# Will this change to a Trainium2 kernel pass its check?

The kernel runs 3 model parts in a row (whispd, granmoe, helium) on the 8 cores of one Trainium2 chip. It is written with Tile and Bass and kept as a source tree under src/, which a build step joins into one file. The check builds it, runs it in the instruction-level simulator with the race detector on, and compares the outputs with a reference. The source before the change passes.

## The change

~~~diff
--- a/src/granmoe/loads.py
+++ b/src/granmoe/loads.py
@@ -5,9 +5,8 @@
     rows = [(k.t.moe_gain_in[:, s : s + n], gain[f : f + 128 * n].rearrange("(p c) -> p c", c=n)) for s, f, n in BLOCKS]
     return rows + [(k.t.gates[:], k.ins["granmoe_gates"][:, :])]
 GATES = {
-    (0, "wg"): [("kv.in1", 8)],
-    (0, "wd"): [(f"heads2.{g}", 4) for g in range(4)],
-    (1, "wd"): [(f"y0.{r}", 2) for r in range(6)],
+    (1, "wg"): [*((f"heads2.{g}", 4) for g in range(4)), ("heads2.left", 16)],
+    (2, "wg"): [(f"y0.{r}", 2) for r in range(6)],
 }
 def weights(k):
     out = []
--- a/src/schedule.py
+++ b/src/schedule.py
@@ -8,72 +8,72 @@
 from src.helium import tokens as helium_tokens
 from src.whispd import cross_attn, cross_kv, cross_q, handover, loads, mlp, norms, out_proj, qkv, self_attn
 def emit(k):
-    every = loads.weights(k) + granmoe_loads.weights(k) + helium_loads.weights(k)
+    first, second = loads.weights(k)
+    every = first + second + granmoe_loads.weights(k) + helium_loads.weights(k)
     index = {load.name: i for i, load in enumerate(every)}
-    enter(k, every)
+    enter(k, every, len(first))
     whispd(k, index)
     granmoe(k, index)
     helium(k, index)
     settle(k)
-def enter(k, every):
+def enter(k, every, n):
     vectors.fetch(k, k.act, "gain", loads.group(k, "gain"))
     stream.issue(k, every[:1], 0)
+    vectors.fetch(k, k.sp, "kv", loads.group(k, "kv"))
+    stream.issue(k, every[1:n], 1)
     vectors.fetch(k, k.sp, "qkv", loads.group(k, "qkv"))
-    stream.issue(k, every[1:], 1)
+    stream.issue(k, every[n:], n)
     tables.logs(k)
     k.locate()
     consts.emit(k)
     exchange.meet(k)
-    for name in ("kv", "cross", "mlp"):
+    for name in ("cross", "mlp"):
         vectors.fetch(k, k.pool, name, loads.group(k, name))
     vectors.fetch(k, k.pool, "granmoe", granmoe_loads.vectors(k))
     vectors.fetch(k, k.pool, "helium", helium_loads.vectors(k))
+def source_tile(k, i, index):
+    cross_kv.keys(k, i, index)
+    cross_kv.values(k, i, index)
+    if i < cross_kv.OWN - 1:
+        cross_kv.turned(k, i + 1, index)
+        cross_kv.lifted(k, i + 1)
 def whispd(k, index):
     t = k.t
     k.pe.wait_ge(k.sem("consts.pool"), 1)
-    warm.spin(k, 46)
-    qkv.seed(k)
+    warm.spin(k, 36)
     norms.enter(k, index)
-    qkv.emit(k, index)
     cross_kv.turned(k, 0, index)
     cross_kv.lifted(k, 0)
+    source_tile(k, 0, index)
+    norms.turn_in(k)
+    cross_kv.copies(k, 0)
+    for i in (1, 2, 3):
+        source_tile(k, i, index)
+        cross_kv.copies(k, i)
+    cross_kv.piece(k, 0)
+    qkv.seed(k)
+    qkv.emit(k, index)
     self_attn.scores(k)
     self_attn.maxima(k)
-    cross_kv.keys(k, 0, index)
+    cross_kv.keys(k, 4, index)
     self_attn.shift(k)
-    cross_kv.values(k, 0, index)
+    cross_kv.values(k, 4, index)
     self_attn.mix(k)
-    cross_kv.turned(k, 1, index)
-    cross_kv.lifted(k, 1)
+    cross_kv.turned(k, 5, index)
     self_attn.turned(k)
     out_proj.gather(k, "heads", t.mix_t, t.mix_all, ("self.dve", 5))
-    cross_kv.copies(k, 0)
-    out_proj.seed_x(k, index)
-    for i in (1, 2):
-        cross_kv.keys(k, i, index)
-        cross_kv.values(k, i, index)
-        cross_kv.copies(k, i)
-        cross_kv.turned(k, i + 1, index)
-        cross_kv.lifted(k, i + 1)
-    cross_kv.turned(k, 4, index)
-    cross_kv.lifted(k, 4)
-    norms.other_gains(k)
-    cross_q.seed(k)
-    out_proj.project(k, "heads", index, "wo", t.mix_all)
-    for i in (3, 4):
-        cross_kv.keys(k, i, index)
-        cross_kv.values(k, i, index)
-    norms.before_cross(k)
-    cross_kv.copies(k, 3)
-    cross_kv.piece(k, 0)
-    cross_kv.turned(k, 5, index)
-    cross_q.emit(k, index)
     cross_kv.lifted(k, 5)
     cross_kv.copies(k, 4)
-    cross_kv.keys(k, 5, index)
-    cross_kv.values(k, 5, index)
-    cross_kv.copies(k, 5, by_act=True)
+    out_proj.seed_x(k, index)
+    source_tile(k, 5, index)
+    cross_kv.copies(k, 5)
     cross_kv.piece(k, 1)
+    cross_q.seed(k)
+    warm.spin(k, 16)
+    norms.other_gains(k)
+    out_proj.project(k, "heads", index, "wo", t.mix_all)
+    norms.before_cross(k)
+    cross_q.emit(k, index)
     out_proj.seed_bias(k)
     cross_attn.emit(k)
     cross_attn.finish(k)
--- a/src/whispd/cross_kv.py
+++ b/src/whispd/cross_kv.py
@@ -20,9 +20,7 @@
     t, ps, mem_t = k.t, k.ps[5 + i % 2], k.t.mem_t[:, i % 2]
     if i == 0:
         need(k, k.pe, index, "wck.0")
-        wait(k, k.pe, ("qkv.dve", 2), ("vec.kv", 48))
-    if i == 1:
-        wait(k, k.pe, ("self.dve", 4))
+        wait(k, k.pe, ("vec.kv", 32), ("consts.dve", 2))
     wait(k, k.pe, ("kv.out", max(3 * i - 3, 0)), ("kv.mem_t", i + 1))
     for n, (out, cols) in enumerate(pair_and_third(ps, 128)):
         row(k.pe, out, t.rows[0:1, B_CK + cols.start : B_CK + cols.stop], t.ones[0:1, 0:128], opens=n == 0)
--- a/src/whispd/cross_q.py
+++ b/src/whispd/cross_q.py
@@ -5,7 +5,7 @@
 from src.whispd.config import B_CQ, E
 from src.whispd.qkv import pair_and_third
 def seed(k):
-    wait(k, k.pe, ("vec.cross", 48))
+    wait(k, k.pe, ("vec.cross", 64), ("self.dve", 5))
     for i, (out, cols) in enumerate(pair_and_third(k.ps[4], 96)):
         row(k.pe, out, k.t.rows[0:1, B_CQ + cols.start : B_CQ + cols.stop], k.t.ones[0:1, 0:96], opens=i == 0)
 def emit(k, index):
--- a/src/whispd/loads.py
+++ b/src/whispd/loads.py
@@ -11,8 +11,8 @@
 GROUPS = {
     "gain": ("g_a", "b_a"),
     "qkv": ("b_q", "b_k", "b_v"),
-    "kv": ("b_ck", "b_cv", "b_o"),
-    "cross": ("g_c", "b_c", "b_cq"),
+    "kv": ("b_ck", "b_cv"),
+    "cross": ("b_o", "g_c", "b_c", "b_cq"),
     "mlp": ("b_co", "g_m", "b_m", "b_up", "b_down"),
 }
 def group(k, name):
@@ -24,19 +24,22 @@
     mem = k.ins["whispd_mem"].rearrange("(i p) d -> p i d", p=128)
     down = k.ins["whispd_w_down"].rearrange("(m p) n -> p m n", p=128)
     mem = [Load(f"mem.{i}", k.t.mem[:, 3 * i : 3 * i + 3, :], mem[:, 3 * i : 3 * i + 3, :]) for i in range(2)]
-    return [
+    first = [
         Load("x", k.t.x[:], k.ins["whispd_x"].rearrange("(p r) d -> r p d", p=2)),
-        *_rows(k, "wq", "w_q"),
-        *_rows(k, "wk", "w_k"),
-        *_rows(k, "wv", "w_v"),
         mem[0],
         *_rows(k, "wck", "w_ck"),
         *_rows(k, "wcv", "w_cv"),
         mem[1],
+    ]
+    heads = (*((f"heads.{g}", 4) for g in range(4)), ("heads.left", 16))
+    return first, [
+        *_rows(k, "wq", "w_q"),
+        *_rows(k, "wk", "w_k"),
+        *_rows(k, "wv", "w_v"),
         *_rows(k, "wo", "w_o", 2),
         *_rows(k, "wcq", "w_cq"),
-        *_rows(k, "wco", "w_co", 2),
-        *_rows(k, "wup", "w_up", 2, tuple((f"heads.{g}", 4) for g in range(4))),
+        *_rows(k, "wco", "w_co", 2, heads),
+        *_rows(k, "wup", "w_up", 2),
         *[Load(f"wdown.{i}", k.t.wdown[:, 3 * i : 3 * i + 3, :], down[:, 3 * i : 3 * i + 3, :]) for i in range(2)],
     ]
 
--- a/src/whispd/norms.py
+++ b/src/whispd/norms.py
@@ -15,10 +15,12 @@
     k.dve.tensor_copy(out=t.gains[:, 0:12], in_=t.gains_in[:, 0:12]).then_inc(k.sem("gains.dve"), 1)
     k.dve.wait_ge(k.sem("gains.dve"), 1)
     k.act.wait_ge(k.sem("gains.dve"), 1)
+def turn_in(k):
+    t = k.t
     ready = [[("ln_a.dve", 8 + 2 * i), ("consts.pool", 1)] for i in range(2)]
     prenorm.transposed(k, "ln_a", 2, _of(k, c.GAIN_A), _of(k, c.BIAS_A), 2, t.h_t, ready)
 def other_gains(k):
-    wait(k, k.dve, ("vec.cross", 48), ("vec.mlp", 80))
+    wait(k, k.dve, ("vec.cross", 64), ("vec.mlp", 80))
     k.dve.tensor_copy(out=k.t.gains[:, 12:36], in_=k.t.gains_in[:, 12:36]).then_inc(k.sem("gains.dve"), 1)
     k.dve.wait_ge(k.sem("gains.dve"), 2)
     k.act.wait_ge(k.sem("gains.dve"), 2)
--- a/src/whispd/out_proj.py
+++ b/src/whispd/out_proj.py
@@ -7,7 +7,7 @@
 HALVES = ((0, 0, 512), (1, 512, 768))
 def seed_x(k, index):
     need(k, k.pe, index, "x")
-    wait(k, k.pe, ("vec.kv", 48))
+    wait(k, k.pe, ("vec.cross", 64))
     x = k.t.x[:].rearrange("q p d -> q (p d)")
     for bank, lo, hi in HALVES:
         out = k.ps[bank][0:ROWS, 0 : hi - lo]
--- a/src/whispd/qkv.py
+++ b/src/whispd/qkv.py
@@ -1,33 +1,29 @@
 from src.common.kinds import ds
 from src.common.matmul import chain, row
 from src.common.order import wait
-from src.common.prenorm import ORDER, ready
 from src.common.stream import need
 from src.whispd.config import B_K, B_Q, B_V, E, ROWS
 def pair_and_third(bank, n):
     return ((bank[:, 0:n], slice(0, 2 * E)), (bank[0:E, n : 2 * n], slice(2 * E, 3 * E)))
 def seed(k):
     t, ps = k.t, k.ps
-    wait(k, k.pe, ("vec.qkv", 48), ("consts.dve", 2))
-    for bank, first in ((4, B_Q), (5, B_K)):
+    wait(k, k.pe, ("vec.qkv", 48), ("consts.dve", 2), ("ln_a.lo", 3), ("ln_a.hi", 3))
+    for bank, first in ((4, B_Q), (2, B_K)):
         for i, (out, cols) in enumerate(pair_and_third(ps[bank], 192)):
             row(k.pe, out, t.rows[0:1, first + cols.start : first + cols.stop], t.ones[0:1, 0:192], opens=i == 0)
     for j in range(2):
-        row(k.pe, ps[6][0:ROWS, j * 192 : j * 192 + 192], t.ones[0:1, 0:96], t.rows[0:1, B_V : B_V + 192], opens=j == 0)
+        row(k.pe, ps[3][0:ROWS, j * 192 : j * 192 + 192], t.ones[0:1, 0:96], t.rows[0:1, B_V : B_V + 192], opens=j == 0)
 def emit(k, index):
     t, ps, pe = k.t, k.ps, k.pe
     done = k.sem("qkv.pe")
-    for bank, name in ((4, "wq"), (5, "wk")):
+    for bank, name in ((4, "wq"), (2, "wk")):
         need(k, pe, index, name + ".0")
         for out, cols in pair_and_third(ps[bank], 192):
-            for c in ORDER:
-                if bank == 4 and cols.start == 0:
-                    ready(k, pe, "ln_a", c)
-                last = chain(pe, out, [(getattr(t, name)[:, c, cols], t.h_t[:, c, :])])
+            last = chain(pe, out, [(getattr(t, name)[:, c, cols], t.h_t[:, c, :]) for c in range(6)])
         last.then_inc(done, 1)
     need(k, pe, index, "wv.0")
     for j in range(2):
-        last = chain(pe, ps[6][0:ROWS, j * 192 : j * 192 + 192], [(t.h_t[:, c, j * 96 : j * 96 + 96], t.wv[:, c, :]) for c in range(6)])
+        last = chain(pe, ps[3][0:ROWS, j * 192 : j * 192 + 192], [(t.h_t[:, c, j * 96 : j * 96 + 96], t.wv[:, c, :]) for c in range(6)])
     last.then_inc(done, 1)
     copies(k)
 def copies(k):
@@ -38,8 +34,8 @@
     k.act.copy(out=t.queries[0:E, 0:3:2, :], in_=both[:, :, mine]).then_inc(act, 1)
     k.act.copy(out=t.queries[0:E, 1, :], in_=ps[4][E : 2 * E, mine]).then_inc(act, 1)
     k.dve.wait_ge(k.sem("qkv.pe"), 2)
-    k.dve.tensor_copy(out=t.keys[0:E, 0:3:2, :], in_=ps[5][0:E, 0:384].rearrange("e (h r) -> e h r", h=2)).then_inc(dve, 1)
-    k.dve.tensor_copy(out=t.keys[0:E, 1, :], in_=ps[5][E : 2 * E, 0:192]).then_inc(dve, 1)
+    k.dve.tensor_copy(out=t.keys[0:E, 0:3:2, :], in_=ps[2][0:E, 0:384].rearrange("e (h r) -> e h r", h=2)).then_inc(dve, 1)
+    k.dve.tensor_copy(out=t.keys[0:E, 1, :], in_=ps[2][E : 2 * E, 0:192]).then_inc(dve, 1)
     k.act.wait_ge(k.sem("qkv.pe"), 3)
-    k.act.copy(out=t.values[:, :, :, 0:E], in_=ps[6][0:ROWS, 0:384].rearrange("r (j h e) -> r j h e", j=2, h=3)).then_inc(act, 1)
+    k.act.copy(out=t.values[:, :, :, 0:E], in_=ps[3][0:ROWS, 0:384].rearrange("r (j h e) -> r j h e", j=2, h=3)).then_inc(act, 1)
 
--- a/src/whispd/self_attn.py
+++ b/src/whispd/self_attn.py
@@ -4,12 +4,12 @@
 from src.common.order import wait
 from src.common.transpose import turn
 from src.whispd.config import E, HEADS, ROWS, SCALE, WIDE
-SHIFTED = (4, 3)
+SHIFTED = (4, 2)
 def scores(k):
     t, ps, pe = k.t, k.ps, k.pe
     ident = t.ident[0:ROWS, 0:ROWS]
     wait(k, pe, ("consts.pool", 5), ("qkv.act", 2), ("qkv.dve", 2))
-    for bank, heads in ((2, (0, 1)), (3, (2,))):
+    for bank, heads in ((4, (0, 1)), (2, (2,))):
         n = len(heads)
         wide = t.mask[:, ds(k.at.pe_mask, 192)].rearrange("q (o r) -> q o r", o=1).broadcast_to([ROWS, n, 192])
         chain(pe, ps[bank][0:ROWS, 0 : n * 192].rearrange("q (h r) -> q h r", h=n), [(ident, wide)], opens=True)
@@ -20,15 +20,15 @@
     t, ps, pe = k.t, k.ps, k.pe
     done, dve = k.sem("self.pe"), k.sem("self.dve")
     k.dve.wait_ge(done, 1)
-    softmax.negated_max(k.dve, t.neg[:, 0:2], ps[2][0:ROWS, 0:384].rearrange("q (h r) -> q h r", h=2)).then_inc(dve, 1)
+    softmax.negated_max(k.dve, t.neg[:, 0:2], ps[4][0:ROWS, 0:384].rearrange("q (h r) -> q h r", h=2)).then_inc(dve, 1)
     k.dve.wait_ge(done, 2)
-    softmax.negated_max(k.dve, t.neg[:, 2:3], ps[3][0:ROWS, 0:192]).then_inc(dve, 1)
+    softmax.negated_max(k.dve, t.neg[:, 2:3], ps[2][0:ROWS, 0:192]).then_inc(dve, 1)
     wait(k, pe, ("qkv.act", 3), ("self.dve", 2))
     for h in range(HEADS):
-        last = softmax.max_row(pe, ps[6][E : E + 1, h * 96 : h * 96 + 96], t.neg[:, h : h + 1], t.ident)
+        last = softmax.max_row(pe, ps[3][E : E + 1, h * 96 : h * 96 + 96], t.neg[:, h : h + 1], t.ident)
     last.then_inc(done, 1)
     k.act.wait_ge(done, 3)
-    k.act.copy(out=t.queries[E : E + 1], in_=ps[6][E : E + 1, 0:288].rearrange("e (h q) -> e h q", h=3)).then_inc(k.sem("self.act"), 1)
+    k.act.copy(out=t.queries[E : E + 1], in_=ps[3][E : E + 1, 0:288].rearrange("e (h q) -> e h q", h=3)).then_inc(k.sem("self.act"), 1)
 def shift(k):
     t, ps, pe = k.t, k.ps, k.pe
     done = k.sem("self.pe")
@@ -50,15 +50,15 @@
     for j in range(2):
         wait(k, pe, ("self.act", 2 + j))
         for h in range(HEADS):
-            last = chain(pe, ps[6][0:ROWS, h * WIDE : h * WIDE + WIDE], [(t.probs[:, j, h * 96 : h * 96 + 96], t.values[:, j, h, :])], opens=j == 0 and h == 0)
+            last = chain(pe, ps[3][0:ROWS, h * WIDE : h * WIDE + WIDE], [(t.probs[:, j, h * 96 : h * 96 + 96], t.values[:, j, h, :])], opens=j == 0 and h == 0)
     last.then_inc(done, 1)
     k.dve.wait_ge(done, 6)
-    mixed = ps[6][0:ROWS, 0 : HEADS * WIDE].rearrange("q (h e) -> q h e", h=HEADS)
+    mixed = ps[3][0:ROWS, 0 : HEADS * WIDE].rearrange("q (h e) -> q h e", h=HEADS)
     softmax.divide(k.dve, t.mixed[:].rearrange("q (h e) -> q h e", h=HEADS), mixed, t.inverse[:], k.sem("self.dve"), 2)
 def turned(k):
     t, done = k.t, k.sem("self.pe")
     wait(k, k.pe, ("self.dve", 4))
-    turn(k.pe, [(k.pb[2][0:32, j * 96 : j * 96 + 96], t.mixed[:, j:192:6]) for j in range(6)], t.ident).then_inc(done, 1)
+    turn(k.pe, [(k.pb[4][0:32, j * 96 : j * 96 + 96], t.mixed[:, j:192:6]) for j in range(6)], t.ident).then_inc(done, 1)
     k.dve.wait_ge(done, 7)
-    k.dve.tensor_copy(out=t.mix_t[:], in_=k.pb[2][0:32, 0:576]).then_inc(k.sem("self.dve"), 1)
+    k.dve.tensor_copy(out=t.mix_t[:], in_=k.pb[4][0:32, 0:576]).then_inc(k.sem("self.dve"), 1)
 
~~~

## Review

The diff moves the cross key/value work of tiles 0 to 3 ahead of qkv, so cross_kv.turned, lifted, keys, values and copies now run on banks and semaphores in a new order. Which banks, waits and increments does src/whispd/cross_kv.py use, and which of them assumed that qkv ran before?

~~~text
$ cat -n src/whispd/cross_kv.py | sed -n '1,80p'
1	from src.common import exchange
2	from src.common.matmul import chain, row
3	from src.common.order import wait
4	from src.common.stream import need
5	from src.common.transpose import turn
6	from src.whispd.config import B_CK, B_CV, E, HEADS
7	from src.whispd.qkv import pair_and_third
8	OWN = 6
9	PIECES = ((0, 4), (4, 6))
10	def turned(k, i, index):
11	    t = k.t
12	    need(k, k.pe, index, f"mem.{i // 3}")
13	    wait(k, k.pe, ("kv.mem_t", i))
14	    turn(k.pe, [(k.pb[7][:, c * 128 : c * 128 + 128], t.mem[:, i, c:768:6]) for c in range(6)], t.ident).then_inc(k.sem("kv.turned"), 1)
15	def lifted(k, i):
16	    t = k.t
17	    wait(k, k.act, ("kv.turned", i + 1), ("kv.pe", max(i - 1, 0)))
18	    k.act.copy(out=t.mem_t[:, i % 2], in_=k.pb[7][:, 0:768].rearrange("p (c r) -> p c r", c=6)).then_inc(k.sem("kv.mem_t"), 1)
19	def keys(k, i, index):
20	    t, ps, mem_t = k.t, k.ps[5 + i % 2], k.t.mem_t[:, i % 2]
21	    if i == 0:
22	        need(k, k.pe, index, "wck.0")
23	        wait(k, k.pe, ("qkv.dve", 2), ("vec.kv", 48))
24	    if i == 1:
25	        wait(k, k.pe, ("self.dve", 4))
26	    wait(k, k.pe, ("kv.out", max(3 * i - 3, 0)), ("kv.mem_t", i + 1))
27	    for n, (out, cols) in enumerate(pair_and_third(ps, 128)):
28	        row(k.pe, out, t.rows[0:1, B_CK + cols.start : B_CK + cols.stop], t.ones[0:1, 0:128], opens=n == 0)
29	        chain(k.pe, out, [(t.wck[:, c, cols], mem_t[:, c, :]) for c in range(6)])
30	def values(k, i, index):
31	    t, ps, mem_t = k.t, k.ps[5 + i % 2], k.t.mem_t[:, i % 2]
32	    if i == 0:
33	        need(k, k.pe, index, "wcv.0")
34	    row(k.pe, ps[:, 256:448], t.ones[0:1, 0:128], t.rows[0:1, B_CV : B_CV + 192])
35	    chain(k.pe, ps[:, 256:448], [(mem_t[:, c, :], t.wcv[:, c, :]) for c in range(6)]).then_inc(k.sem("kv.pe"), 1)
36	def copies(k, i, by_act=False):
37	    t, ps, out = k.t, k.ps[5 + i % 2], k.sem("kv.out")
38	    engine, copy = (k.act, k.act.copy) if by_act else (k.dve, k.dve.tensor_copy)
39	    wait(k, engine, ("kv.pe", i + 1), ("kv.out", 3 * i))
40	    copy(out=t.keys_c[0:E, i, 0:3:2, :], in_=ps[0:E, 0:256].rearrange("e (h r) -> e h r", h=2)).then_inc(out, 1)
41	    copy(out=t.keys_c[0:E, i, 1, :], in_=ps[E : 2 * E, 0:128]).then_inc(out, 1)
42	    copy(out=t.values_c[:, i, :, 0:E], in_=ps[:, 256:448].rearrange("r (h e) -> r h e", h=HEADS)).then_inc(out, 1)
43	def piece(k, n):
44	    t, (lo, hi) = k.t, PIECES[n]
45	    wait(k, k.pool, ("kv.out", 3 * hi))
46	    flat = lambda ap: ap.rearrange("p i h e -> p (i h e)")
47	    exchange.across_halves(k, f"kv.in{n}", [
48	        (flat(t.keys_c[0:E, OWN + lo : OWN + hi]), flat(t.keys_c[0:E, lo:hi])),
49	        (flat(t.values_c[:, OWN + lo : OWN + hi]), flat(t.values_c[:, lo:hi])),
50	    ])
~~~

cross_kv.py lines 19-35 put keys and values on banks 5 and 6, with waits kv.out 3*i-3 and kv.mem_t i+1, and the qkv.dve and self.dve guards fall at tiles 0 and 1. From the diff's tiles mem_t, mem, h_t and wq, and from keys_c: where are the tiles and weight tiles placed?

~~~text
$ grep -rnE 'mem_t|h_t\b|keys_c|"wq"|"wck"|"wcv"|heads2\.left|heads\.left|"mem"|kv\.in1|\.left' src
src/schedule.py:125:    sent = {"meet": 16, "heads": 16, "kv.in0": 8, "kv.in1": 8, "heads2": 16, "slices": 16, "x2_in": 16, "x2": 16, "y1_in": 16, "mix_h": 16, "y1": 8}
src/schedule.py:126:    exchange.left(k, k.pool, *sent.items())
src/schedule.py:127:    exchange.left_by_some(k, "y0", 16, handover.READERS)
src/schedule.py:128:    exchange.left_by_some(k, "y0_rest", 8, handover.OTHERS)
src/schedule.py:130:    exchange.left(k, k.pool, ("y2", 8))
src/common/consts.py:22:    for step, out in enumerate((t.keys[64:65], t.keys_c[64:65]), 3):
src/common/exchange.py:5:    k.pool.remote_sem_update_broadcast(k.sem("meet"), k.sem("meet.left"), replica_group_size=8)
src/common/exchange.py:7:    return k.pool.remote_dma_broadcast_einops(out, src, k.sem(name), k.sem(name + ".left"), repeat=pattern, sizes=sizes or None)
src/common/exchange.py:9:    return k.pool.remote_dma_broadcast_einops(out, src, k.sem(name), k.sem(name + ".left"), rearrange=pattern, sizes=sizes or None)
src/common/exchange.py:16:        k.pool.remote_dma_fused(sends, local_sem=k.sem(name + ".left"))
src/common/exchange.py:20:        k.pool.remote_dma_fused(sends, local_sem=k.sem(name + ".left"))
src/common/exchange.py:25:            k.pool.remote_dma_fused(sends, local_sem=k.sem(name + ".left"))
src/common/exchange.py:30:            k.pool.remote_dma_fused(sends, local_sem=k.sem(name + ".left"))
src/common/exchange.py:38:        engine.wait_ge(k.sem(name + ".left"), count)
src/whispd/cross_attn.py:21:    chain(k.pe, bank[0:ROWS, :].rearrange("q (i r) -> q i r", i=4), [(t.queries_c[0:E, h, :], t.keys_c[0:E, 4 * j : 4 * j + 4, h, :])], opens=True).then_inc(k.sem("cross.s"), 1)
src/whispd/cross_attn.py:37:    wait(k, k.pe, ("cross.exp", u - 1) if u >= 2 else ("kv.mem_t", 6))
src/whispd/cross_attn.py:40:        last = k.pe.matmul(bank[:, i * 96 : i * 96 + 96], lhsT=t.keys_c[:, 4 * j + i, h, :], rhs=t.queries_c[:, h, :], start=i == 0, stop=True, skip_group_check=True)
src/whispd/cross_q.py:18:            last = chain(k.pe, out, [(t.wcq[:, c, cols], t.h_t[:, c, 0:96])])
src/whispd/cross_kv.py:13:    wait(k, k.pe, ("kv.mem_t", i))
src/whispd/cross_kv.py:18:    k.act.copy(out=t.mem_t[:, i % 2], in_=k.pb[7][:, 0:768].rearrange("p (c r) -> p c r", c=6)).then_inc(k.sem("kv.mem_t"), 1)
src/whispd/cross_kv.py:20:    t, ps, mem_t = k.t, k.ps[5 + i % 2], k.t.mem_t[:, i % 2]
src/whispd/cross_kv.py:26:    wait(k, k.pe, ("kv.out", max(3 * i - 3, 0)), ("kv.mem_t", i + 1))
src/whispd/cross_kv.py:29:        chain(k.pe, out, [(t.wck[:, c, cols], mem_t[:, c, :]) for c in range(6)])
src/whispd/cross_kv.py:31:    t, ps, mem_t = k.t, k.ps[5 + i % 2], k.t.mem_t[:, i % 2]
src/whispd/cross_kv.py:35:    chain(k.pe, ps[:, 256:448], [(mem_t[:, c, :], t.wcv[:, c, :]) for c in range(6)]).then_inc(k.sem("kv.pe"), 1)
src/whispd/cross_kv.py:40:    copy(out=t.keys_c[0:E, i, 0:3:2, :], in_=ps[0:E, 0:256].rearrange("e (h r) -> e h r", h=2)).then_inc(out, 1)
src/whispd/cross_kv.py:41:    copy(out=t.keys_c[0:E, i, 1, :], in_=ps[E : 2 * E, 0:128]).then_inc(out, 1)
src/whispd/cross_kv.py:48:        (flat(t.keys_c[0:E, OWN + lo : OWN + hi]), flat(t.keys_c[0:E, lo:hi])),
src/whispd/mlp.py:25:            last = chain(k.pe, _hidden(k, m), [(t.wup[:, c, 128 * m : 128 * m + 128], t.h_t[:, c, 0:96])])
src/whispd/mlp.py:28:    exchange.left(k, k.act, ("kv.in0", 8), ("kv.in1", 8))
src/whispd/plan.py:5:    ("wq", [128, 6, 192], BF16),
src/whispd/plan.py:8:    ("mem", [128, 6, 768], BF16),
src/whispd/plan.py:9:    ("wck", [128, 6, 192], BF16),
src/whispd/plan.py:10:    ("wcv", [128, 6, 192], BF16),
src/whispd/plan.py:25:    ("h_t", [128, 6, 192], BF16),
src/whispd/plan.py:41:    ("keys_c", [65, 12, 3, 128], BF16),
src/whispd/plan.py:43:    ("mem_t", [128, 2, 6, 128], BF16),
src/whispd/plan.py:52:OVER_KEYS, _ = lay("state", AT["keys_c"], [
src/whispd/plan.py:56:OWN, OVER_END = lay("state", AT["keys_c"] + 7680, [("own", [24, 768], BF16)])
src/whispd/plan.py:59:OVER_MEM, _ = lay("state", AT["mem_t"] + 1536, [("y0_rest", [64, 768], BF16)])
(56 lines in all)
~~~

The grep shows src/whispd/plan.py lines 5-59 placing tiles by lay over keys_c and mem_t, among them own and y0_rest, while the left semaphores are drained in mlp.py line 28 and schedule.py lines 125-130. Which tiles lie on which bytes, and which later tiles take over keys_c and mem_t?

~~~text
$ cat -n src/whispd/plan.py | sed -n '1,75p'
1	from src.common import plan as shared
2	from src.common.arena import lay
3	from src.common.kinds import BF16, F32
4	STREAM, _ = lay("stream", 0, [
5	    ("wq", [128, 6, 192], BF16),
6	    ("wk", [128, 6, 192], BF16),
7	    ("wv", [128, 6, 192], BF16),
8	    ("mem", [128, 6, 768], BF16),
9	    ("wck", [128, 6, 192], BF16),
10	    ("wcv", [128, 6, 192], BF16),
11	    ("wo", [128, 6, 768], BF16),
12	    ("wcq", [128, 6, 192], BF16),
13	    ("wco", [128, 6, 768], BF16),
14	    ("wup", [128, 6, 768], BF16),
15	    ("wdown", [128, 6, 768], BF16),
16	])
17	CONSTS, CONSTS_END = lay("consts", shared.END, [
18	    ("rows", [1, 4224], BF16),
19	    ("gains_in", [128, 36], BF16),
20	    ("gains", [128, 36], F32),
21	])
22	STATE, STATE_END = lay("state", 0, [
23	    ("x", [96, 2, 768], BF16),
24	    ("xn", [96, 2, 768], BF16),
25	    ("h_t", [128, 6, 192], BF16),
26	    ("ln_stats", [96, 2, 2, 6], F32),
27	    ("ln_mean", [96, 2, 2], F32),
28	    ("ln_rstd", [96, 2], F32),
29	    ("ln_shift", [96, 1], F32),
30	    ("neg", [96, 3], BF16),
31	    ("neg9", [96, 9], F32),
32	    ("inverse", [96, 3], F32),
33	    ("queries", [65, 3, 96], BF16),
34	    ("keys", [65, 3, 192], BF16),
35	    ("values", [96, 2, 3, 65], BF16),
36	    ("probs", [96, 2, 288], BF16),
37	    ("mixed", [96, 192], BF16),
38	    ("mix_t", [32, 576], BF16),
39	    ("mix_all", [128, 6, 96], BF16),
40	    ("queries_c", [65, 3, 96], BF16),
41	    ("keys_c", [65, 12, 3, 128], BF16),
42	    ("values_c", [128, 12, 3, 65], BF16),
43	    ("mem_t", [128, 2, 6, 128], BF16),
44	    ("mix_t2", [32, 576], BF16),
45	    ("mix_all2", [128, 6, 96], BF16),
46	    ("slices", [96, 768], BF16),
47	    ("y0", [128, 768], BF16),
48	])
49	AT = {name: at for name, _, _, _, at in STATE}
50	OVER_X, _ = lay("state", AT["x"], [("probs_c", [128, 3, 12, 96], BF16)])
51	OVER_PROBS, _ = lay("state", AT["x"], [("quarter_x", [96, 768], F32)])
52	OVER_KEYS, _ = lay("state", AT["keys_c"], [
53	    ("hid_t", [128, 6, 96], BF16),
54	    ("part", [96, 768], BF16),
55	])
56	OWN, OVER_END = lay("state", AT["keys_c"] + 7680, [("own", [24, 768], BF16)])
57	AT |= {name: at for name, _, _, _, at in OVER_KEYS}
58	assert OVER_END <= AT["values_c"]
59	OVER_MEM, _ = lay("state", AT["mem_t"] + 1536, [("y0_rest", [64, 768], BF16)])
60	PLACES = STREAM + CONSTS + STATE + OWN + OVER_MEM + OVER_X + OVER_PROBS + OVER_KEYS
~~~

The previous grep placed mem, wq, wck, wcv and keys_c in src/whispd/plan.py and named the lay helper there. The diff also reorders the weight loads of src/whispd/loads.py and the GATES of src/granmoe/loads.py. What does src/granmoe/loads.py say about each gate?

~~~text
$ cat -n src/granmoe/loads.py | sed -n '1,40p'
1	from src.common.stream import Load
2	from src.granmoe.config import BLOCKS, EXPERTS
3	def vectors(k):
4	    gain = k.ins["granmoe_g_m"]
5	    rows = [(k.t.moe_gain_in[:, s : s + n], gain[f : f + 128 * n].rearrange("(p c) -> p c", c=n)) for s, f, n in BLOCKS]
6	    return rows + [(k.t.gates[:], k.ins["granmoe_gates"][:, :])]
7	GATES = {
8	    (0, "wg"): [("kv.in1", 8)],
9	    (0, "wd"): [(f"heads2.{g}", 4) for g in range(4)],
10	    (1, "wd"): [(f"y0.{r}", 2) for r in range(6)],
11	}
12	def weights(k):
13	    out = []
14	    for e in range(EXPERTS):
15	        for short, name in (("wg", "gate"), ("wu", "up")):
16	            src, dst = k.ins["granmoe_w_" + name], getattr(k.t, f"{short}{e}")
17	            for s, f, n in BLOCKS:
18	                after = GATES.get((e, short), ()) if s == 0 else ()
19	                out.append(Load(f"{short}{e}.{s}", dst[:, s : s + n, :], src[e, f : f + 128 * n, :].rearrange("(p c) n -> p c n", c=n), after))
20	        out.append(Load(f"wd{e}", getattr(k.t, f"wd{e}")[:], k.ins["granmoe_w_down"][e].rearrange("(p c) n -> p c n", c=4), GATES.get((e, "wd"), ())))
21	    return out
~~~

plan.py lines 4-16 start the stream region at offset 0 with wq, and src/granmoe/loads.py lines 7-11 hold back loads on kv.in1, heads2 and y0, three entries that the diff replaces. What does lay in src/common/arena.py do with the stream region, and does it allow later loads over the same bytes?

~~~text
$ cat -n src/common/arena.py | sed -n '1,60p'
1	import math
2	from types import SimpleNamespace
3	from concourse import mybir
4	from src.common.kinds import BF16, F32, width
5	FIRST, END = 16512, 229344
6	REGIONS = {}
7	_at = 0
8	for _name, _size in (("stream", 61440), ("experts", 98304), ("consts", 12800), ("state", 40288)):
9	    REGIONS[_name] = (_at, _size)
10	    _at += _size
11	assert FIRST + _at <= END, FIRST + _at
12	def lay(region, start, rows):
13	    out, at = [], start
14	    for name, shape, dtype in rows:
15	        size = math.prod(shape[1:]) * width(dtype)
16	        out.append((name, shape, dtype, region, at))
17	        at += -(-size // 32) * 32
18	    assert at <= REGIONS[region][1], (region, start, at)
19	    return out, at
20	def place(nc, placings):
21	    t = SimpleNamespace()
22	    for name, shape, dtype, region, at in placings:
23	        tensor = nc.alloc_sbuf_tensor_at(name, list(shape), dtype, offset=FIRST + REGIONS[region][0] + at)
24	        setattr(t, name, tensor)
25	    return t
26	def banks(psum):
27	    wide = psum[:, :].bitcast(BF16)
28	    f32 = [psum[:, 512 * b : 512 * (b + 1)] for b in range(8)]
29	    b16 = [wide[:, 1024 * b : 1024 * (b + 1)] for b in range(8)]
30	    return f32, b16
31	def slab(nc):
32	    return (
33	        nc.sbuf_tensor("slab", [128, END - FIRST], mybir.dt.uint8),
34	        nc.psum_tensor("banks", [128, 8 * 512], F32),
35	    )
~~~

arena.py lines 8-30 fix each tile at its region offset plus FIRST and cut PSUM into eight banks, with no check that two tiles of one region stay apart. Which lay call in src/granmoe/plan.py uses the experts region, and where are the wg, wu and wd tiles?

~~~text
$ grep -rnE 'lay\(|def |\("w[gud]|f"w[gud]' src/granmoe/plan.py
4:EXPERTS, _ = lay("experts", 0, [(f"{n}{e}", [128, 4, 1024] if n == "wd" else [128, 8, 512], BF16) for e in range(4) for n in ("wg", "wu", "wd")])
5:CONSTS, CONSTS_END = lay("consts", before.CONSTS_END, [
14:LOW, LOW_END = lay("state", 0, [
22:HIGH, HIGH_END = lay("state", before.AT["keys_c"], [
28:FAR, FAR_END = lay("state", before.AT["values_c"], [
~~~

src/granmoe/plan.py line 4 gives the twelve expert tiles 8192 bytes each, 98304 together, which is the size of the experts region, so they do not overlap one another. In src/common/stream.py, which the loads import, how does issue order queues and gates, and what count does need wait for?

~~~text
$ cat -n src/common/stream.py | sed -n '1,60p'
1	RING = 8
2	class Load:
3	    def __init__(self, name, dst, src, after=()):
4	        self.name, self.dst, self.src, self.after = name, dst, src, after
5	def slot(k, i):
6	    return k.sem(f"stream.{i % RING}")
7	def issue(k, loads, first):
8	    for i, load in enumerate(loads, first):
9	        for name, count in load.after:
10	            k.sp.wait_ge(k.sem(name), count)
11	        if i >= RING:
12	            k.sp.wait_ge(slot(k, i), 16 * (i // RING))
13	        k.sp.dma_start(out=load.dst, in_=load.src).then_inc(slot(k, i), 16)
14	def need(k, engine, index, name):
15	    i = index[name]
16	    engine.wait_ge(slot(k, i), 16 * (i // RING + 1))
~~~

stream.py lines 5-16 count each load in a ring of eight slots by its index, and issue holds the slot before a reuse, so a reorder keeps need exact. Hazards still open: turn_in banks against 5, 6 and 7, warm.spin's bank after seed_x, vec.kv counts, consts before keys, and meet before the earlier piece 0. Which banks and waits do the shared helpers use?

~~~text
$ grep -rnE '(ps|pb)\[|def spin|def meet|def transposed|def gather|wait|consts\.|for .* in .*(ORDER|enumerate)|^ORDER|then_inc' src/common
src/common/warm.py:1:def spin(k, count, bank=7):
src/common/warm.py:3:        k.pe.matmul(k.ps[bank][:, 0:128], lhsT=k.t.ident[:], rhs=k.t.ident[:], start=True, stop=True, skip_group_check=True)
src/common/stream.py:8:    for i, load in enumerate(loads, first):
src/common/stream.py:10:            k.sp.wait_ge(k.sem(name), count)
src/common/stream.py:12:            k.sp.wait_ge(slot(k, i), 16 * (i // RING))
src/common/stream.py:13:        k.sp.dma_start(out=load.dst, in_=load.src).then_inc(slot(k, i), 16)
src/common/stream.py:16:    engine.wait_ge(slot(k, i), 16 * (i // RING + 1))
src/common/order.py:1:def wait(k, engine, *conditions):
src/common/order.py:3:        engine.wait_ge(k.sem(name), count)
src/common/consts.py:2:from src.common.order import wait
src/common/consts.py:6:    p, d = k.sem("consts.pool"), k.sem("consts.dve")
src/common/consts.py:11:    dve.memset(t.mask_t[:, 2, :], HIDDEN).then_inc(d, 1)
src/common/consts.py:14:    dve.memset(t.ones[:], 1.0).then_inc(d, 1)
src/common/consts.py:16:    dve.memset(t.values_c[:, 0:6, :, 64], 1.0).then_inc(d, 1)
src/common/consts.py:17:    wait(k, pool, ("consts.dve", 1))
src/common/consts.py:18:    for step, (out, op, sign, n) in enumerate(((t.ident[:], NE, 1, 128), (t.mask[:, 96:192], GE, 1, 96), (t.mask_t[:, 1, :], GE, -1, 96))):
src/common/consts.py:19:        wait(k, pool, ("consts.pool", step))
src/common/consts.py:21:        pool.affine_select(out=out, in_=out, compare_op=op, fill=fill, base=0, pattern=[[-sign, n]], channel_multiplier=sign).then_inc(p, 1)
src/common/consts.py:22:    for step, out in enumerate((t.keys[64:65], t.keys_c[64:65]), 3):
src/common/consts.py:23:        wait(k, pool, ("consts.pool", step))
src/common/consts.py:24:        pool.memset(out, 1.0).then_inc(p, 1)
src/common/consts.py:26:    t, dve, d = k.t, k.dve, k.sem("consts.dve")
src/common/consts.py:30:            dve.tensor_reduce(out=out[:], in_=copies, axis=FREE, op=ADD).then_inc(d, 1)
src/common/consts.py:31:        dve.tensor_tensor(out=t.batch[:], in0=t.ident[0:64, 0:24], in1=t.ident[0:64, 32:56], op=ADD).then_inc(d, 1)
src/common/vectors.py:3:        engine.dma_start(out=out, in_=src).then_inc(k.sem(f"vec.{group}"), 16)
src/common/matmul.py:3:    for i, (lhs_t, rhs) in enumerate(pairs):
src/common/exchange.py:4:def meet(k):
src/common/exchange.py:6:def gather(k, name, out, src, pattern, **sizes):
src/common/exchange.py:32:    engine.wait_ge(k.sem(name), count)
src/common/exchange.py:35:        engine.wait_ge(k.sem(f"{name}.{sender}"), count)
src/common/exchange.py:38:        engine.wait_ge(k.sem(name + ".left"), count)
src/common/exchange.py:50:        for i, tensor in enumerate(tensors if rank != ROOT else ()):
src/common/exchange.py:51:            k.pool.wait_ge(k.sem("blank"), i)
src/common/exchange.py:52:            k.pool.memset(tensor[:], 0.0).then_inc(k.sem("blank"), 1)
src/common/exchange.py:53:            k.pool.wait_ge(k.sem("blank"), i + 1)
src/common/softmax.py:11:    dve.reciprocal(out=inverse, in_=mixed[:, :, wide - 1]).then_inc(sem, 1)
src/common/softmax.py:12:    dve.wait_ge(sem, at + 1)
src/common/softmax.py:14:    return dve.tensor_tensor(out=out, in0=mixed[:, :, 0 : wide - 1], in1=by_head, op=MUL).then_inc(sem, 1)
src/common/prenorm.py:2:from src.common.order import wait
src/common/prenorm.py:7:    for i, tile in enumerate(tiles):
(69 lines in all)
~~~

warm.py line 1 puts spin on bank 7 and cross_kv.py line 26 has PE wait kv.mem_t 6 before the second spin, so that bank is free for it. The grep was cut off at prenorm.py. Which banks, engines and counts does prenorm.transposed use with base 2, and do ln_a.lo 3 and ln_a.hi 3 cover all readers of banks 2 and 3?

~~~text
$ cat -n src/common/prenorm.py | sed -n '1,60p'
1	from src.common.kinds import ADD, FN, MUL, SUB
2	from src.common.order import wait
3	from src.common.transpose import turn
4	EPS = 1e-5
5	def statistics(k, name, tiles):
6	    t, d = k.t, k.sem(name + ".dve")
7	    for i, tile in enumerate(tiles):
8	        for j, (src, _, waits) in enumerate(tile):
9	            wait(k, k.dve, *waits)
10	            k.dve.bn_stats(out=t.ln_stats[:, i, j, :], in_=src).then_inc(d, 1)
11	        k.dve.wait_ge(d, 3 * i + 2)
12	        k.dve.bn_aggr(out=t.ln_mean[:, i, :], in_=t.ln_stats[:, i].rearrange("p a b -> p (a b)")).then_inc(d, 1)
13	        rstd(k, name, i)
14	def rstd(k, name, i):
15	    t, a = k.t, k.sem(name + ".act")
16	    wait(k, k.act, (name + ".dve", 3 * i + 3))
17	    k.act.activation(out=t.ln_rstd[:, i : i + 1], in_=t.ln_mean[:, i, 1:2], func=FN.Ln, bias=EPS).then_inc(a, 1)
18	    k.act.wait_ge(a, 2 * i + 1)
19	    k.act.activation(out=t.ln_rstd[:, i : i + 1], in_=t.ln_rstd[:, i : i + 1], func=FN.Exp, scale=-0.5).then_inc(a, 1)
20	def normalize(k, name, tiles):
21	    t, d = k.t, k.sem(name + ".dve")
22	    for i, tile in enumerate(tiles):
23	        k.dve.wait_ge(k.sem(name + ".act"), 2 * i + 2)
24	        for src, first, _ in tile:
25	            xn = t.xn[:, i, first : first + src.shape[-1]]
26	            k.dve.tensor_scalar(out=xn, in0=src, scalar1=t.ln_mean[:, i, 0:1], scalar2=t.ln_rstd[:, i : i + 1], op0=SUB, op1=MUL).then_inc(d, 1)
27	def normalize_banks(k, name, tile):
28	    t, d = k.t, k.sem(name + ".dve")
29	    (one, _, _), (two, first, _) = tile
30	    k.dve.wait_ge(k.sem(name + ".act"), 2)
31	    k.dve.scalar_tensor_tensor(out=t.ln_shift[:], in0=t.ln_mean[:, 0, 0:1], scalar=-1.0, in1=t.ln_rstd[:, 0:1], op0=MUL, op1=MUL).then_inc(d, 1)
32	    k.dve.tensor_scalar(out=t.xn[:, 0, 0:first], in0=one, scalar1=t.ln_mean[:, 0, 0:1], scalar2=t.ln_rstd[:, 0:1], op0=SUB, op1=MUL).then_inc(d, 1)
33	    wait(k, k.act, (name + ".dve", 4))
34	    k.act.activation(out=t.xn[:, 0, first:768], in_=two, func=FN.Identity, scale=t.ln_rstd[:, 0:1], bias=t.ln_shift[:, 0:1]).then_inc(k.sem(name + ".act"), 1)
35	def transposed(k, name, m, gain, bias, bank, out, ready_at):
36	    t, rows = k.t, 96 * m
37	    for i in range(m):
38	        wait(k, k.pe, *ready_at[i])
39	        for part in (0, 1):
40	            dst = k.pb[bank + part]
41	            last = turn(k.pe, [(dst[:, c * rows + i * 96 : c * rows + i * 96 + 96], t.xn[:, i, 3 * part + c : 768 : 6]) for c in range(3)], t.ident)
42	            if i == m - 1:
43	                last.then_inc(k.sem(name + ".pe"), 1)
44	    k.dve.wait_ge(k.sem(name + ".pe"), 1)
45	    for c in range(3):
46	        src = k.pb[bank][:, c * rows : (c + 1) * rows]
47	        k.dve.tensor_scalar(out=out[:, c, :], in0=src, scalar1=gain[:, c : c + 1], scalar2=bias[:, c : c + 1], op0=MUL, op1=ADD).then_inc(k.sem(name + ".lo"), 1)
48	    k.act.wait_ge(k.sem(name + ".pe"), 2)
49	    for c in range(3, 6):
50	        src = k.pb[bank + 1][:, (c - 3) * rows : (c - 2) * rows]
51	        k.act.activation(out=out[:, c, :], in_=src, func=FN.Identity, scale=gain[:, c : c + 1], bias=bias[:, c : c + 1]).then_inc(k.sem(name + ".hi"), 1)
52	def residual(k, name, tile, gain, bias, bank, out):
53	    statistics(k, name, [tile])
54	    normalize_banks(k, name, tile)
55	    transposed(k, name, 1, gain, bias, bank, out, [[(name + ".dve", 5), (name + ".act", 3)]])
56	ORDER = (0, 3, 1, 4, 2, 5)
57	def ready(k, engine, name, c):
58	    engine.wait_ge(k.sem(name + (".lo" if c < 3 else ".hi")), c % 3 + 1)
~~~

prenorm.py lines 35-51 use banks 2 and 3, with lo and hi raised three times each for those reads, so the qkv.seed wait on 3 and 3 covers the reuse and banks 5-7 are untouched. In self_attn, scores now go to banks 4 and 2, where shift also writes under SHIFTED; which waits separate those uses?

~~~text
$ cat -n src/whispd/self_attn.py | sed -n '7,64p'
7	SHIFTED = (4, 3)
8	def scores(k):
9	    t, ps, pe = k.t, k.ps, k.pe
10	    ident = t.ident[0:ROWS, 0:ROWS]
11	    wait(k, pe, ("consts.pool", 5), ("qkv.act", 2), ("qkv.dve", 2))
12	    for bank, heads in ((2, (0, 1)), (3, (2,))):
13	        n = len(heads)
14	        wide = t.mask[:, ds(k.at.pe_mask, 192)].rearrange("q (o r) -> q o r", o=1).broadcast_to([ROWS, n, 192])
15	        chain(pe, ps[bank][0:ROWS, 0 : n * 192].rearrange("q (h r) -> q h r", h=n), [(ident, wide)], opens=True)
16	        for i, h in enumerate(heads):
17	            last = chain(pe, ps[bank][0:ROWS, i * 192 : i * 192 + 192], [(t.queries[0:E, h, :], t.keys[0:E, h, :])])
18	        last.then_inc(k.sem("self.pe"), 1)
19	def maxima(k):
20	    t, ps, pe = k.t, k.ps, k.pe
21	    done, dve = k.sem("self.pe"), k.sem("self.dve")
22	    k.dve.wait_ge(done, 1)
23	    softmax.negated_max(k.dve, t.neg[:, 0:2], ps[2][0:ROWS, 0:384].rearrange("q (h r) -> q h r", h=2)).then_inc(dve, 1)
24	    k.dve.wait_ge(done, 2)
25	    softmax.negated_max(k.dve, t.neg[:, 2:3], ps[3][0:ROWS, 0:192]).then_inc(dve, 1)
26	    wait(k, pe, ("qkv.act", 3), ("self.dve", 2))
27	    for h in range(HEADS):
28	        last = softmax.max_row(pe, ps[6][E : E + 1, h * 96 : h * 96 + 96], t.neg[:, h : h + 1], t.ident)
29	    last.then_inc(done, 1)
30	    k.act.wait_ge(done, 3)
31	    k.act.copy(out=t.queries[E : E + 1], in_=ps[6][E : E + 1, 0:288].rearrange("e (h q) -> e h q", h=3)).then_inc(k.sem("self.act"), 1)
32	def shift(k):
33	    t, ps, pe = k.t, k.ps, k.pe
34	    done = k.sem("self.pe")
35	    strip = t.mask_t[:].rearrange("r j q -> r (j q)")
36	    for j, bank in enumerate(SHIFTED):
37	        hidden = strip[:, ds(k.at.pe_mask + 96 * j, 96)].rearrange("r (o q) -> r o q", o=1).broadcast_to([ROWS, HEADS, 96])
38	        chain(pe, ps[bank][0:ROWS, 0:288].rearrange("r (h q) -> r h q", h=3), [(t.ident[0:ROWS, 0:ROWS], hidden)], opens=True)
39	    wait(k, pe, ("self.act", 1))
40	    for j, bank in enumerate(SHIFTED):
41	        for h in range(HEADS):
42	            last = chain(pe, ps[bank][0:ROWS, h * 96 : h * 96 + 96], [(t.keys[:, h, j * 96 : j * 96 + 96], t.queries[:, h, :])])
43	        last.then_inc(done, 1)
44	        k.act.wait_ge(done, 4 + j)
45	        softmax.weights(k.act, t.probs[:, j, :], ps[bank][0:ROWS, 0:288], SCALE).then_inc(k.sem("self.act"), 1)
46	def mix(k):
47	    t, ps, pe = k.t, k.ps, k.pe
48	    done = k.sem("self.pe")
49	    wait(k, pe, ("consts.dve", 3))
50	    for j in range(2):
51	        wait(k, pe, ("self.act", 2 + j))
52	        for h in range(HEADS):
53	            last = chain(pe, ps[6][0:ROWS, h * WIDE : h * WIDE + WIDE], [(t.probs[:, j, h * 96 : h * 96 + 96], t.values[:, j, h, :])], opens=j == 0 and h == 0)
54	    last.then_inc(done, 1)
55	    k.dve.wait_ge(done, 6)
56	    mixed = ps[6][0:ROWS, 0 : HEADS * WIDE].rearrange("q (h e) -> q h e", h=HEADS)
57	    softmax.divide(k.dve, t.mixed[:].rearrange("q (h e) -> q h e", h=HEADS), mixed, t.inverse[:], k.sem("self.dve"), 2)
58	def turned(k):
59	    t, done = k.t, k.sem("self.pe")
60	    wait(k, k.pe, ("self.dve", 4))
61	    turn(k.pe, [(k.pb[2][0:32, j * 96 : j * 96 + 96], t.mixed[:, j:192:6]) for j in range(6)], t.ident).then_inc(done, 1)
62	    k.dve.wait_ge(done, 7)
63	    k.dve.tensor_copy(out=t.mix_t[:], in_=k.pb[2][0:32, 0:576]).then_inc(k.sem("self.dve"), 1)
~~~

The self_attn lines close that reuse: maxima has PE wait self.dve 2 and qkv.act 3 before shift writes, mix waits self.act 2 and 3, and turned waits self.dve 4. From the diff's kv.out, vec.kv and vec.cross: who else in src waits on those counts, and which k.ps or k.pb banks do the later whispd stages take?

~~~text
$ grep -rnE 'vec\.(kv|cross)|kv\.(out|in)|k\.p[sb]\[|residual\(|def before_cross|BANKS|meet' src
src/schedule.py:26:    exchange.meet(k)
src/schedule.py:120:    output.residual(k)
src/schedule.py:124:    exchange.landed(k, k.pool, "meet")
src/schedule.py:125:    sent = {"meet": 16, "heads": 16, "kv.in0": 8, "kv.in1": 8, "heads2": 16, "slices": 16, "x2_in": 16, "x2": 16, "y1_in": 16, "mix_h": 16, "y1": 8}
src/common/warm.py:3:        k.pe.matmul(k.ps[bank][:, 0:128], lhsT=k.t.ident[:], rhs=k.t.ident[:], start=True, stop=True, skip_group_check=True)
src/common/exchange.py:4:def meet(k):
src/common/exchange.py:5:    k.pool.remote_sem_update_broadcast(k.sem("meet"), k.sem("meet.left"), replica_group_size=8)
src/common/prenorm.py:40:            dst = k.pb[bank + part]
src/common/prenorm.py:46:        src = k.pb[bank][:, c * rows : (c + 1) * rows]
src/common/prenorm.py:50:        src = k.pb[bank + 1][:, (c - 3) * rows : (c - 2) * rows]
src/common/prenorm.py:52:def residual(k, name, tile, gain, bias, bank, out):
src/whispd/cross_attn.py:13:    bank = k.ps[2 + n % RING]
src/whispd/cross_attn.py:15:        wait(k, k.pe, ("cq.act", 2), ("kv.out", 12))
src/whispd/cross_attn.py:17:        wait(k, k.pe, ("kv.out", 18))
src/whispd/cross_attn.py:18:        exchange.landed(k, k.pe, f"kv.in{j - 1}", 8)
src/whispd/cross_attn.py:30:    src = k.ps[2 + h][E : E + 1, 0:96]
src/whispd/cross_attn.py:36:    bank = k.ps[SHIFTED[u % 2]]
src/whispd/cross_attn.py:50:        last = chain(k.pe, k.ps[6][0:ROWS, h * WIDE : h * WIDE + WIDE], [(t.probs_c[:, h, i, :], t.values_c[:, i, h, :])], opens=h == 0 and i == 0)
src/whispd/cross_attn.py:74:    mixed = k.ps[6][0:ROWS, 0 : HEADS * WIDE].rearrange("q (h e) -> q h e", h=HEADS)
src/whispd/cross_attn.py:77:    turn(k.pe, [(k.pb[2][0:32, j * 96 : j * 96 + 96], t.mixed[:, j:192:6]) for j in range(6)], t.ident).then_inc(k.sem("cross.turned"), 1)
src/whispd/cross_attn.py:79:    k.dve.tensor_copy(out=t.mix_t2[:], in_=k.pb[2][0:32, 0:576]).then_inc(k.sem("cross.mix_t"), 1)
src/whispd/cross_q.py:8:    wait(k, k.pe, ("vec.cross", 48))
src/whispd/cross_q.py:9:    for i, (out, cols) in enumerate(pair_and_third(k.ps[4], 96)):
src/whispd/cross_q.py:12:    t, ps = k.t, k.ps[4]
src/whispd/cross_kv.py:14:    turn(k.pe, [(k.pb[7][:, c * 128 : c * 128 + 128], t.mem[:, i, c:768:6]) for c in range(6)], t.ident).then_inc(k.sem("kv.turned"), 1)
src/whispd/cross_kv.py:18:    k.act.copy(out=t.mem_t[:, i % 2], in_=k.pb[7][:, 0:768].rearrange("p (c r) -> p c r", c=6)).then_inc(k.sem("kv.mem_t"), 1)
src/whispd/cross_kv.py:20:    t, ps, mem_t = k.t, k.ps[5 + i % 2], k.t.mem_t[:, i % 2]
src/whispd/cross_kv.py:23:        wait(k, k.pe, ("qkv.dve", 2), ("vec.kv", 48))
src/whispd/cross_kv.py:26:    wait(k, k.pe, ("kv.out", max(3 * i - 3, 0)), ("kv.mem_t", i + 1))
src/whispd/cross_kv.py:31:    t, ps, mem_t = k.t, k.ps[5 + i % 2], k.t.mem_t[:, i % 2]
src/whispd/cross_kv.py:37:    t, ps, out = k.t, k.ps[5 + i % 2], k.sem("kv.out")
src/whispd/cross_kv.py:39:    wait(k, engine, ("kv.pe", i + 1), ("kv.out", 3 * i))
src/whispd/cross_kv.py:45:    wait(k, k.pool, ("kv.out", 3 * hi))
src/whispd/cross_kv.py:47:    exchange.across_halves(k, f"kv.in{n}", [
src/whispd/handover.py:24:        chain(k.pe, k.ps[2 + bank][0:OWN, 0 : hi - lo], [(t.fold24[:], t.slices[:, lo:hi])], opens=True).then_inc(k.sem("hand.pe"), 1)
src/whispd/handover.py:26:    k.act.copy(out=t.own[:, 0:512], in_=k.ps[2][0:OWN, :]).then_inc(k.sem("hand.act"), 1)
src/whispd/handover.py:28:    k.dve.tensor_copy(out=t.own[:, 512:768], in_=k.ps[3][0:OWN, 0:256]).then_inc(k.sem("hand.dve"), 1)
src/whispd/mlp.py:14:        row(k.pe, k.ps[6 + bank][0:ROWS, 0 : hi - lo], t.quarter[0:1, 0:96], t.rows[0:1, B_DOWN + lo : B_DOWN + hi], opens=True)
src/whispd/mlp.py:16:    return k.ps[4 + m // 3][:, m % 3 * 96 : m % 3 * 96 + 96]
src/whispd/mlp.py:28:    exchange.left(k, k.act, ("kv.in0", 8), ("kv.in1", 8))
(98 lines in all)
~~~

In the part printed, cross_attn.py lines 15-18 wait kv.out 12 and 18, no printed vec.kv or vec.cross wait lacks its edit in the diff, and meet shows a wait in schedule.py line 124 while the list stopped at mlp.py. Piece 0 now precedes the heads gather: which code waits for meet, who still waits on vec.kv and vec.cross, and which loads overlay the stream region?

~~~text
$ grep -rnE '"meet|landed\(|across_halves|\.remote_|exchange\.gather|vec\.(kv|cross)|lay\("(stream|experts)|Load\(.*(after|GATES)|^ +\([0-9], "|ln_c' src
src/schedule.py:124:    exchange.landed(k, k.pool, "meet")
src/schedule.py:125:    sent = {"meet": 16, "heads": 16, "kv.in0": 8, "kv.in1": 8, "heads2": 16, "slices": 16, "x2_in": 16, "x2": 16, "y1_in": 16, "mix_h": 16, "y1": 8}
src/common/exchange.py:5:    k.pool.remote_sem_update_broadcast(k.sem("meet"), k.sem("meet.left"), replica_group_size=8)
src/common/exchange.py:7:    return k.pool.remote_dma_broadcast_einops(out, src, k.sem(name), k.sem(name + ".left"), repeat=pattern, sizes=sizes or None)
src/common/exchange.py:9:    return k.pool.remote_dma_broadcast_einops(out, src, k.sem(name), k.sem(name + ".left"), rearrange=pattern, sizes=sizes or None)
src/common/exchange.py:16:        k.pool.remote_dma_fused(sends, local_sem=k.sem(name + ".left"))
src/common/exchange.py:17:def across_halves(k, name, moves):
src/common/exchange.py:20:        k.pool.remote_dma_fused(sends, local_sem=k.sem(name + ".left"))
src/common/exchange.py:25:            k.pool.remote_dma_fused(sends, local_sem=k.sem(name + ".left"))
src/common/exchange.py:30:            k.pool.remote_dma_fused(sends, local_sem=k.sem(name + ".left"))
src/common/exchange.py:31:def landed(k, engine, name, count=LANDED):
src/common/exchange.py:43:                landed(k, k.pool, name, count)
src/whispd/cross_attn.py:18:        exchange.landed(k, k.pe, f"kv.in{j - 1}", 8)
src/whispd/cross_q.py:8:    wait(k, k.pe, ("vec.cross", 48))
src/whispd/cross_q.py:17:                ready(k, k.pe, "ln_c", c)
src/whispd/cross_kv.py:23:        wait(k, k.pe, ("qkv.dve", 2), ("vec.kv", 48))
src/whispd/cross_kv.py:47:    exchange.across_halves(k, f"kv.in{n}", [
src/whispd/plan.py:4:STREAM, _ = lay("stream", 0, [
src/whispd/out_proj.py:10:    wait(k, k.pe, ("vec.kv", 48))
src/whispd/out_proj.py:17:    wait(k, k.pe, ("vec.mlp", 80), ("ln_c.dve", 5), ("ln_c.act", 3))
src/whispd/loads.py:22:    return [Load(f"{dst}.{i}", w[:, n * i : n * i + n, :], src[:, n * i : n * i + n, :], after if i == 0 else ()) for i in range(pieces)]
src/whispd/norms.py:21:    wait(k, k.dve, ("vec.cross", 48), ("vec.mlp", 80))
src/whispd/norms.py:26:    prenorm.residual(k, "ln_c", residual(k, "heads"), _of(k, c.GAIN_C), _of(k, c.BIAS_C), 2, k.t.h_t[:, :, 0:96])
src/granmoe/plan.py:4:EXPERTS, _ = lay("experts", 0, [(f"{n}{e}", [128, 4, 1024] if n == "wd" else [128, 8, 512], BF16) for e in range(4) for n in ("wg", "wu", "wd")])
src/granmoe/loads.py:8:    (0, "wg"): [("kv.in1", 8)],
src/granmoe/loads.py:9:    (0, "wd"): [(f"heads2.{g}", 4) for g in range(4)],
src/granmoe/loads.py:10:    (1, "wd"): [(f"y0.{r}", 2) for r in range(6)],
src/granmoe/loads.py:19:                out.append(Load(f"{short}{e}.{s}", dst[:, s : s + n, :], src[e, f : f + 128 * n, :].rearrange("(p c) n -> p c n", c=n), after))
src/granmoe/loads.py:20:        out.append(Load(f"wd{e}", getattr(k.t, f"wd{e}")[:], k.ins["granmoe_w_down"][e].rearrange("(p c) n -> p c n", c=4), GATES.get((e, "wd"), ())))
src/granmoe/combine.py:16:    exchange.landed(k, k.pe, "x2_in")
src/granmoe/combine.py:25:    exchange.gather(k, "x2", t.x2[:], t.x2_own[:], "R i c -> S (R i) c")
src/granmoe/combine.py:27:    exchange.landed(k, k.pool, "x2")
src/granmoe/combine.py:31:    exchange.landed(k, k.pe, "y1_in")
src/helium/tokens.py:9:    exchange.landed(k, k.pe, "x2")
src/helium/output.py:14:    exchange.landed(k, k.pe, "mix_h")
src/helium/plan.py:5:STREAM, _ = lay("stream", 0, [
src/helium/attend.py:48:    exchange.gather(k, "mix_h", t.mix_hall[:].rearrange("p j b -> p (j b)"), t.mix_ht[:], "R e c -> S (R e) c")
~~~

The last list shows meet waited for in schedule.py line 124 alone, the remaining vec.kv and vec.cross waits at lines the diff edits, and a helium stream overlay in src/helium/plan.py line 5 whose gates were not read. The PSUM, vector-count and ring hazards close on read lines; the overlay, the left counters and values_c ones stay open. Does the changed kernel pass?

## Verdict

1. The change runs source tiles 0-3 before qkv, moves qkv and self-attention to banks 4, 2 and 3, reorders loads and moves gates.
2. Banks 5 and 6 were guarded by qkv.dve 2 and self.dve 4 (cross_kv.py 23-25). Those users now leave these banks; reuse is held by kv.out 3*i-3 (line 26). Keys 4 needs kv.out 9, keys 5 needs 12; copies 2 and 3 precede them.
3. Bank 7: turned waits kv.mem_t i; the second spin (warm.py 1) follows the PE wait on kv.mem_t 6.
4. Banks 2 and 3: turn_in reads them (prenorm.py 39-51); qkv.seed waits ln_a.lo 3 and ln_a.hi 3. Scores wait qkv.act 2 and qkv.dve 2, shift follows self.dve 2, turned follows self.act 3, cross_q.seed waits self.dve 5.
5. Counts: vec.kv has two vectors, 32; vec.cross four, 64; the waits listed on both are edited. The ring in stream.py 5-16 follows the new indices.
6. Orders: keys 1 needs lifted 1, which ACT runs before turn_in; copies 0 follows turn_in on DVE. No cycle appears.
7. Piece 0 before heads: meet is waited for in settle alone, so no wait is lost.
8. Open: helium's overlay gates, the left counters now awaited on SP, and values_c ones before piece 0. Each likely holds; for the values_c ones, the copies follow the memset on DVE.

Forecast: passes.

## The check

~~~text
tile_stack_whispd_granmoe_helium.py: 45 modules, 1481 lines
Relative error of output 0 in the simulator: 4.667e-03
Relative error of output 1 in the simulator: 5.052e-03
Relative error of output 2 in the simulator: 5.985e-03
1 passed
~~~

## What the pass rests on

The run passed, with relative errors below 6.0e-03. The wait on self.dve 5 in cross_q.seed is new: DVE copies bank 4 into mix_t in self_attn.turned before PE seeds bank 4 again. Between the two, PE runs tile 5 and seed_x. Does any PE wait in src/whispd/out_proj.py seed_x already follow that DVE copy?

~~~text
$ cat -n src/whispd/out_proj.py | sed -n '1,40p'
1	from src.common import exchange
2	from src.common.kinds import ds
3	from src.common.matmul import chain, row
4	from src.common.order import wait
5	from src.common.stream import need
6	from src.whispd.config import B_CO, B_O, ROWS
7	HALVES = ((0, 0, 512), (1, 512, 768))
8	def seed_x(k, index):
9	    need(k, k.pe, index, "x")
10	    wait(k, k.pe, ("vec.cross", 64))
11	    x = k.t.x[:].rearrange("q p d -> q (p d)")
12	    for bank, lo, hi in HALVES:
13	        out = k.ps[bank][0:ROWS, 0 : hi - lo]
14	        chain(k.pe, out, [(k.t.ident[0:ROWS, 0:ROWS], x[:, ds(k.at.pe_half + lo, hi - lo)])], opens=True)
15	        row(k.pe, out, k.t.ones[0:1, 0:96], k.t.rows[0:1, B_O + lo : B_O + hi])
16	def seed_bias(k):
17	    wait(k, k.pe, ("vec.mlp", 80), ("ln_c.dve", 5), ("ln_c.act", 3))
18	    for bank, lo, hi in HALVES:
19	        row(k.pe, k.ps[bank][0:ROWS, 0 : hi - lo], k.t.ones[0:1, 0:96], k.t.rows[0:1, B_CO + lo : B_CO + hi])
20	def gather(k, name, src, out, after):
21	    wait(k, k.pool, after)
22	    exchange.within_half(k, name, lambda g, member: (out[32 * g : 32 * g + 32].rearrange("p j q -> p (j q)"), src[:]))
23	def project(k, name, index, weights, mixed):
24	    w = getattr(k.t, weights)
25	    for i in range(2):
26	        need(k, k.pe, index, f"{weights}.{i}")
27	    exchange.landed_by_each(k, k.pe, name, 4, 4)
28	    for bank, lo, hi in HALVES:
29	        chain(k.pe, k.ps[bank][0:ROWS, 0 : hi - lo], [(mixed[:, j, :], w[:, j, lo:hi]) for j in range(6)]).then_inc(k.sem(name + ".pe"), 1)
30	def residual(k, name):
31	    return [(k.ps[bank][0:ROWS, 0 : hi - lo], lo, [(name + ".pe", bank + 1)]) for bank, lo, hi in HALVES]
~~~

out_proj.py lines 8-15 show seed_x waiting on the x load and on vec.cross 64, neither raised by that DVE copy, and keys 5 needs kv.out 12, raised by copies that stand ahead of it. With self.dve 5 taken from cross_q.seed and vec.cross 64 kept, does the race detector report bank 4?

self.dve 5 guards bank 4. self_attn.turned transposes the mixed heads into pb[4] and DVE copies that bank into mix_t, raising self.dve to 5; cross_q.seed then has PE write its bias rows into ps[4]. PE's waits between, on the x load, kv.mem_t 6, kv.out 12 and vec.cross 64, do not follow that copy. Without self.dve 5 the DVE read and the PE write of bank 4 should be unordered, so the race detector should stop the run.

~~~diff
--- a/src/whispd/cross_q.py
+++ b/src/whispd/cross_q.py
@@ -5,7 +5,7 @@
 from src.whispd.config import B_CQ, E
 from src.whispd.qkv import pair_and_third
 def seed(k):
-    wait(k, k.pe, ("vec.cross", 64), ("self.dve", 5))
+    wait(k, k.pe, ("vec.cross", 64))
     for i, (out, cols) in enumerate(pair_and_third(k.ps[4], 96)):
         row(k.pe, out, k.t.rows[0:1, B_CQ + cols.start : B_CQ + cols.stop], k.t.ones[0:1, 0:96], opens=i == 0)
 def emit(k, index):
~~~

Likely a data race: RaceCondition on PSUM bank 4 between the DVE copy into mix_t in self_attn.turned and the PE bias row of cross_q.seed; the build itself should succeed.

~~~text
tile_stack_whispd_granmoe_helium.py: 45 modules, 1481 lines
E   concourse.bass_interp.WorkerRaceCondition: Worker process crashed during simulation: 1 (exit code 1), 2 (exit code 1), 3 (exit code 1), 4 (exit code 1), 5 (exit code 1), 6 (exit code 1), 7 (exit code 1), 8 (exit code 1)
E   Worker 1 raised bass_rust.PsumBankConflict: PSUM bank conflict (core 0): PE WRITE(banks) and the earlier DVE READ(banks) both use PSUM bank 4, partitions 0-31, and nothing orders them: the earlier instruction is DVE instruction #43 and engine PE is only synchronized with DVE instructions through #42. Two engines may not access one 2048-byte PSUM bank within the same 32-partition quadrant at the same time, reads included and whether or not their bytes overlap (here partitions 0-31 on DVE and 0-127 on PE): the bank is one single-ported RAM per partition and the hardware does not arbitrate. On trn2 the NEFF runs to completion and NRT reports TRAINIUM_NC_ERROR_TYPE_PSUM_COLLISION (NRT_EXEC_COMPLETED_WITH_ERR, code 1004), a colliding read can return corrupted data and a colliding Activation or DVE write is mostly dropped; measured for every pairing of a PE write, an Activation read or write and a DVE read or write in one block, clean across quadrants and across banks. Order the two with a semaphore wait, or put them on different banks. (neuron-cc's scheduler fences such pairs, in a pa
E   Prior Instruction I-1824 : DVE TensorCopy wait:S[self.pe]>=7 out=[dt.bfloat16@timed_kernel/mix_t_133_set:[[576, 32], [1, 576]]] in=[dt.bfloat16@banks_set+4096:[[8192, 32], [1, 576]]]  update:S[self.dve]++1 layer=timed_kernel
E   Current Instruction I-3922 :  PE Matmult wait:S[vec.cross]>=64 out=[dt.float32@banks_set+2048:[[4096, 128], [1, 96]]] in=[dt.bfloat16@timed_kernel/ones_95_set:[[192, 1], [1, 96]], dt.bfloat16@timed_kernel/rows_115_set+576:[[4224, 1], [1, 128]]] start_tensor_calc=True stop_tensor_calc=True tile_size=(32, 128) tile_position=(0, 0)  layer=timed_kernel
E   Prior READ AP: PhysicalAccessPattern(ap=[[8192, 32], [1, 576]], offset=4096, dtype=dt.bfloat16, dynamic_ap_info=None, memref='banks', memsetref='banks_set', shape_register=None, bass_ap=None)
E   Current WRITE AP: PhysicalAccessPattern(ap=[[4096, 128], [1, 96]], offset=2048, dtype=dt.float32, dynamic_ap_info=None, memref='banks', memsetref='banks_set', shape_register=None, bass_ap=None)
E   Prior Instruction Traceback:
E     File "test_sim_stack_whispd_granmoe_helium.py", line 1161, in test_tile_stack_whispd_granmoe_helium
E       _rtest()
E     File "test_sim_stack_whispd_granmoe_helium.py", line 867, in test_tile_stack_whispd_granmoe_helium
E       _ret = tile_stack_whispd_granmoe_helium_kernel(tc, ins, outs)
E     File "src/main.py:19, in tile_stack_whispd_granmoe_helium_kernel
E       schedule__emit(k)
E     File "src/schedule.py:15, in schedule__emit
E       schedule__whispd(k, index)
E     File "src/schedule.py:63, in schedule__whispd
E       whispd_self_attn__turned(k)
E     File "src/whispd/self_attn.py:63, in whispd_self_attn__turned
E       k.dve.tensor_copy(out=t.mix_t[:], in_=k.pb[4][0:32, 0:576]).then_inc(k.sem("self.dve"), 1)
E   Current Instruction Traceback:
E     File "test_sim_stack_whispd_granmoe_helium.py", line 1161, in test_tile_stack_whispd_granmoe_helium
E       _rtest()
E     File "test_sim_stack_whispd_granmoe_helium.py", line 867, in test_tile_stack_whispd_granmoe_helium
E       _ret = tile_stack_whispd_granmoe_helium_kernel(tc, ins, outs)
E     File "src/main.py:19, in tile_stack_whispd_granmoe_helium_kernel
E       schedule__emit(k)
E     File "src/schedule.py:15, in schedule__emit
E       schedule__whispd(k, index)
E     File "src/schedule.py:71, in schedule__whispd
E       whispd_cross_q__seed(k)
E     File "src/whispd/cross_q.py:10, in whispd_cross_q__seed
E       common_matmul__row(k.pe, out, k.t.rows[0:1, whispd_config__B_CQ + cols.start : whispd_config__B_CQ + cols.stop], k.t.ones[0:1, 0:96], opens=i == 0)
E     File "src/common/matmul.py:7, in common_matmul__row
E       return common_matmul__chain(pe, out, [(ones, bias)], opens)
E     File "src/common/matmul.py:4, in common_matmul__chain
E       last = pe.matmul(out, lhsT=lhs_t, rhs=rhs, start=opens and i == 0, stop=i == len(pairs) - 1, skip_group_check=True)
E   (The other workers' errors are in this exception's `raised`, and on stderr.)
1 failed
~~~

## Why

The change moves the transpose in self_attn.turned from bank 2 to bank 4; DVE copies it from there into mix_t, raising self.dve to 5. cross_q.seed has PE write bank 4 afterwards and now waits for self.dve 5. The changed kernel passed. With that wait alone removed, all eight workers crashed, and worker 1 raised PsumBankConflict: nothing orders PE's bias row in cross_q.seed after that DVE copy on bank 4. The runs do not isolate the kv.out waits, the ln_a waits or the moved load gates.

For cross_q.seed's write to bank 4, the versions that passed had a PE wait behind the last read of that bank by another engine (self.act 2 in self_attn.mix before the change, self.dve 5 after it); the version without one failed.

Read before the verdict: src/whispd/cross_kv.py:1-80, src/whispd/plan.py:1-75, src/granmoe/loads.py:1-40, src/common/arena.py:1-60, src/common/stream.py:1-60, src/common/prenorm.py:1-60, src/whispd/self_attn.py:7-64.
